# Will this change to a Trainium2 kernel pass its check?

The kernel runs 3 model parts in a row (internlm, longf, tinymoe) on the 8 cores of one Trainium2 chip. It is written with Tile and Bass and kept as a source tree under src/, which a build step joins into one file. The check builds it, runs it in the instruction-level simulator with the race detector on, and compares the outputs with a reference. The source before the change passes.

## The change

~~~diff
--- a/src/common/softmax.py
+++ b/src/common/softmax.py
@@ -3,10 +3,7 @@
     for n, score in enumerate(scores):
         low, bias, total = (small[:, m, n : n + 1] for m in range(3))
         nc.vector.reduce_max(low, score, axis=FREE, negate=True)
-        if scale == 1.0:
-            bias = low
-        else:
-            nc.vector.tensor_single_scalar(bias, low, scale, ALU.mult)
+        nc.vector.tensor_single_scalar(bias, low, scale, ALU.mult)
         nc.scalar.activation(weights[n], score, FN.Exp, bias=bias, scale=scale, accum_out=total)
 def normalize(nc, weights, small):
     for n, tile in enumerate(weights):
--- a/src/internlm/attention.py
+++ b/src/internlm/attention.py
@@ -24,11 +24,11 @@
 def weigh(k, plan, i):
     begin_weights(k, plan, i)
     end_weights(k, plan, i)
-def flip_weights(k, plan, i, engines=("dve", "act")):
+def flip_weights(k, plan, i):
     count = i + 1
     turned = plan.weightsT.take()
-    turns = k.flips if count == TILES else k.turns
-    for g, engine in enumerate(engines):
+    turns = k.pairs if count == TILES else k.turns
+    for g, engine in enumerate(("dve", "act")):
         bank = turns.take("turn", [P, count, P], BF16)
         flip(k.nc, bank, [plan.weighted[i][g][:, j, :] for j in range(count)], k.consts.ident)
         copy(k.nc, engine, turned[:, :count, g, :], bank[:])
--- a/src/internlm/output.py
+++ b/src/internlm/output.py
@@ -12,15 +12,14 @@
     return plan.y_far[:, i * FAR_COLUMNS : (i + 1) * FAR_COLUMNS]
 def own_first(plan):
     return plan.y_far[:, TILES * FAR_COLUMNS :]
-def project_near(k, plan, i):
+def project_near(k, link, plan, i):
     out = project_columns(k, k.outputs, plan, i, plan.w_near, plan.x_near[:, i, :])
     if i == 0:
         copy(k.nc, "act", own_first(plan), out[:])
         return
-    plan.own[i] = plan.y.take()
-    copy(k.nc, "act" if i == TILES - 1 else "dve", plan.own[i][:], out[:])
-def send_near(link, plan, i):
-    link.gather(plan.y_near[i][:], plan.own[i][:], "R t c -> S t R c")
+    y = plan.y.take()
+    copy(k.nc, "dve", y[:], out[:])
+    link.gather(plan.y_near[i][:], y[:], "R t c -> S t R c")
 def project_far(k, plan, i):
     out = project_columns(k, k.far, plan, i, plan.w_far, plan.x_far[:, i, :])
     copy(k.nc, "act", own_far(plan, i), out[:])
--- a/src/internlm/plan.py
+++ b/src/internlm/plan.py
@@ -46,7 +46,7 @@
         self.weightsT = s.ring("weightsT", [P, TILES, QUERIES, P], BF16, 1, "attn1")
         self.small = s.ring("small", [P, 4, QUERIES], F32, 4, "attn1")
         self.mix = s.ring("mix", [P, QUERIES, P], BF16, 3, "attn1")
-        self.scaled, self.flipped, self.projected, self.heads, self.scored, self.weighted, self.own = {}, {}, {}, {}, {}, {}, {}
+        self.scaled, self.flipped, self.projected, self.heads, self.scored, self.weighted = {}, {}, {}, {}, {}, {}
     def angles_of(self, i):
         part = next(n for n, tiles in enumerate(ANGLE_PARTS) if i in tiles)
         return [t[:, i - ANGLE_PARTS[part][0], :] for t in self.angles[part]]
--- a/src/longf/attention.py
+++ b/src/longf/attention.py
@@ -3,7 +3,7 @@
 from src.common.pe import chain, flip
 from src.common.softmax import softmax
 from src.common.types import BF16, CORES, F32, P
-from src.longf.config import HEAD, HEADS, NEAR, NEAR_TILES, TILES
+from src.longf.config import HEAD, HEADS, NEAR, NEAR_TILES, SCALE, TILES
 @dataclass(frozen=True)
 class Group:
     queries: slice
@@ -23,17 +23,18 @@
     out = k.scores.take("score2", [group.count, width], F32)
     mine = slice(h * HEAD, (h + 1) * HEAD)
     keys = plan.qkT[mine, 1, group.keys[0] * P : (group.keys[-1] + 1) * P]
-    for n, (at, mask) in enumerate(masks(k, plan, group)):
-        lhsT = k.consts.ident[: group.count, : group.count]
-        k.nc.tensor.matmul(out[:, at : at + mask.shape[-1]], lhsT=lhsT, rhs=mask[:], start=n == 0, stop=False, skip_group_check=True)
-    k.nc.tensor.matmul(out[:], lhsT=plan.qkT[mine, 0, group.queries], rhs=keys, start=False, stop=True, skip_group_check=True)
+    k.nc.tensor.matmul(out[:], lhsT=plan.qkT[mine, 0, group.queries], rhs=keys, start=True, stop=False)
+    adds = masks(k, plan, group)
+    for last, (at, mask) in enumerate(adds, 1):
+        pair = (k.consts.ident[: group.count, : group.count], mask[:])
+        chain(k.nc, out[:, at : at + mask.shape[-1]], [pair], start=False, stop=last == len(adds))
     return out
 def score_heads(k, plan, group):
     plan.scored[group] = [score(k, plan, group, h)[:] for h in range(HEADS)]
 def soften(k, plan, group):
     tiles = plan.weighted[group] = [plan.weights.take() for _ in range(HEADS)]
     flat = [t[: group.count].rearrange("t j r -> t (j r)")[:, : len(group.keys) * P] for t in tiles]
-    softmax(k.nc, flat, plan.scored[group], 1.0, plan.small.take()[: group.count])
+    softmax(k.nc, flat, plan.scored[group], SCALE, plan.small.take()[: group.count])
 def weigh(k, plan, group):
     score_heads(k, plan, group)
     soften(k, plan, group)
@@ -49,8 +50,9 @@
 def mix_values(k, plan, group, out):
     sums = k.sums.take("mix2", [P, group.count], F32)
     for h in range(HEADS):
+        at = 2 * HEADS * HEAD + h * HEAD
         turned = plan.weighted[group][h]
-        pairs = [(plan.v[:, key, h * HEAD : (h + 1) * HEAD], turned[:, n, : group.count]) for n, key in enumerate(group.keys)]
+        pairs = [(plan.qkv[:, key, at : at + HEAD], turned[:, n, : group.count]) for n, key in enumerate(group.keys)]
         chain(k.nc, sums[h * HEAD : (h + 1) * HEAD, :], pairs)
     copy(k.nc, "act", out, sums[:] if group.count == NEAR else sums[:].rearrange("e (s t) -> e s t", s=CORES))
 def owned(plan, j):
--- a/src/longf/plan.py
+++ b/src/longf/plan.py
@@ -1,7 +1,7 @@
 from src.common.arena import D
 from src.common.memory import BIASES, EARLY, GATHERED, LATE, PARTS, WEIGHTS2, WORK, WORK_END, X_OWN, Y_ALL
 from src.common.types import BF16, CORES, F32, P
-from src.longf.config import HALF, HEAD, HEADS, HIDDEN_STEPS, NEAR, NEAR_OWN, NEAR_TILES, OWN, QKV, ROWS, STEPS, TILES, TOKENS, WIDTH
+from src.longf.config import HALF, HEADS, HIDDEN_STEPS, NEAR, NEAR_OWN, NEAR_TILES, OWN, QKV, ROWS, STEPS, TILES, TOKENS, WIDTH
 class Plan:
     def __init__(self, k):
         a = k.arena
@@ -21,14 +21,13 @@
         self.weights = s.ring("weights2", [P, 3, P], BF16, 4, "attn2-crit2")
         self.weightsT = s.ring("weights2T", [P, 3, P], BF16, 4, "attn2-crit2")
         self.small = s.ring("small2", [P, 4, HEADS], F32, 4, "attn2-crit2")
-        self.v = s.take("v2", [P, TILES, HEADS * HEAD], BF16, "attn2-crit2")
-        self.qk = s.ring("qk2", [P, 2 * HEADS * HEAD], BF16, 2, "attn2-crit2")
+        self.qkv = s.take("qkv2", [P, TILES, QKV], BF16, "attn2-crit2")
         self.qkT = s.take("qk2T", [P, 2, TOKENS], BF16, "attn2-crit2")
         s = k.area(WORK, WORK_END - 1760)
         self.mix = s.take("mix2", [P, TOKENS], BF16, "attn2-ffn2")
         self.mix_all = s.take("mix2_all", [P, CORES, OWN], BF16, "attn2-ffn2")
         self.near_wide = s.ring("near_wide", [NEAR, WIDTH], BF16, 1, "crit2")
-        self.scored, self.weighted, self.flipped, self.projected = {}, {}, {}, {}
+        self.scored, self.weighted, self.flipped = {}, {}, {}
     def _near(self, k):
         s = k.area(LATE, LATE + 24_576)
         self.xT = s.ring("x2T", [P, STEPS, P], BF16, 2, "attn2-crit2")
--- a/src/longf/qkv.py
+++ b/src/longf/qkv.py
@@ -1,36 +1,15 @@
 from src.common.evac import copy
 from src.common.pe import chain, flip
-from src.common.types import ALU, BF16, F32, P
-from src.longf.config import HEAD, HEADS, QKV, ROW_QKV, ROWS, SCALE, STEPS
+from src.common.types import BF16, F32, P
+from src.longf.config import HEAD, HEADS, QKV, ROW_QKV, ROWS, STEPS
 WIDE = HEADS * HEAD
-QUERY, KEY, VALUE = range(3)
-def columns(which):
-    return slice(which * WIDE, (which + 1) * WIDE)
 def project(k, plan, j):
     out = k.sums.take("qkv2", [P, QKV], F32)
     bias = (k.consts.row(ROW_QKV, ROWS, P), plan.rows[:, 0:QKV])
     chain(k.nc, out[:], [bias, *((plan.flipped[j][:, s, :], plan.w_qkv[:, s, :]) for s in range(STEPS))])
-    plan.projected[j] = plan.qk.take()
-    copy(k.nc, "act", plan.projected[j][:], out[:, : 2 * WIDE])
-    copy(k.nc, "act", plan.v[:, j, :], out[:, columns(VALUE)])
+    copy(k.nc, "act", plan.qkv[:, j, :], out[:])
 def flip_heads(k, plan, j):
     bank = k.flips.take("flip", [P, 2, P], BF16)
-    flip(k.nc, bank, [plan.projected[j][:, columns(n)] for n in (QUERY, KEY)], k.consts.ident)
-    tokens = slice(j * P, (j + 1) * P)
-    k.nc.vector.tensor_single_scalar(plan.qkT[:, QUERY, tokens], bank[:, QUERY, :], SCALE, ALU.mult)
-    copy(k.nc, "dve", plan.qkT[:, KEY, tokens], bank[:, KEY, :])
-def project_flipped(k, plan, j, *parts):
-    out, ones, tokens = k.sums.take("qkv2", [P, len(parts), P], F32), k.consts.row(ROW_QKV, ROWS, P), slice(j * P, (j + 1) * P)
-    for n, which in enumerate(parts):
-        bias, w = plan.rows[:, columns(which)], plan.w_qkv[:, :, columns(which)]
-        steps = [(plan.flipped[j][:, s, :], w[:, s, :]) for s in range(STEPS)]
-        pairs = [(ones, bias), *steps] if which == VALUE else [(bias, ones), *((w, xT) for xT, w in steps)]
-        chain(k.nc, out[:, n, :], pairs)
-    for n, which in enumerate(parts):
-        if which == VALUE:
-            copy(k.nc, "act", plan.v[:, j, :], out[:, n, :])
-        elif which == KEY:
-            copy(k.nc, "dve", plan.qkT[:, KEY, tokens], out[:, n, :])
-        else:
-            k.nc.scalar.mul(plan.qkT[:, QUERY, tokens], out[:, n, :], SCALE)
+    flip(k.nc, bank, [plan.qkv[:, j, n * WIDE : (n + 1) * WIDE] for n in range(2)], k.consts.ident)
+    copy(k.nc, "dve", plan.qkT[:, :, j * P : (j + 1) * P], bank[:])
 
--- a/src/longf/tokens.py
+++ b/src/longf/tokens.py
@@ -1,14 +1,12 @@
 from src.common.evac import copy
 from src.common.pe import cut, flip
 from src.common.types import BF16, P
-from src.longf.config import FIRST_TILE, STEPS
+from src.longf.config import FIRST_TILE, STEPS, TILES
 def rows_of(before, j):
     return before.y_near[FIRST_TILE + j][:].rearrange("t r c -> t (r c)")
 def flip_tokens(k, plan, before, j):
     plan.flipped[j] = plan.xT.take()
-    blocks, half = cut(rows_of(before, j)), STEPS // 2
-    for h, engine in enumerate(("dve", "act")):
-        bank, mine = k.flips.take("flip", [P, half, P], BF16), slice(h * half, (h + 1) * half)
-        flip(k.nc, bank, blocks[mine], k.consts.ident)
-        copy(k.nc, engine, plan.flipped[j][:, mine, :], bank[:])
+    bank = k.flips.take("flip", [P, STEPS, P], BF16)
+    flip(k.nc, bank, cut(rows_of(before, j)), k.consts.ident)
+    copy(k.nc, "act" if j == TILES - 1 else "dve", plan.flipped[j][:], bank[:])
 
--- a/src/schedule.py
+++ b/src/schedule.py
@@ -61,10 +61,9 @@
             "weigh": lambda i: attention1.weigh(k, p, i),
             "begin_weights": lambda i: attention1.begin_weights(k, p, i),
             "end_weights": lambda i: attention1.end_weights(k, p, i),
-            "flip_weights": lambda i, *engines: attention1.flip_weights(k, p, i, engines or ("dve", "act")),
+            "flip_weights": lambda i: attention1.flip_weights(k, p, i),
             "mix": lambda i: attention1.mix_values(k, self.link, p, i),
-            "near_out": lambda i: output1.project_near(k, p, i),
-            "send_near": lambda i: output1.send_near(self.link, p, i),
+            "near_out": lambda i: output1.project_near(k, self.link, p, i),
             "far_out": lambda i: output1.project_far(k, p, i),
             "send_far": lambda: output1.send_far(self.link, p),
             "store_near": lambda *tiles: output1.store_near(k, p, tiles),
@@ -119,8 +118,6 @@
             "flip2": lambda j: tokens2.flip_tokens(k, p, self.one, j),
             "project2": lambda j: qkv2.project(k, p, j),
             "flip_heads2": lambda j: qkv2.flip_heads(k, p, j),
-            "keys2": lambda j: qkv2.project_flipped(k, p, j, qkv2.KEY, qkv2.VALUE),
-            "queries2": lambda j: qkv2.project_flipped(k, p, j, qkv2.QUERY),
             "links": lambda n: (near_links, last_links)[n](),
             "load_heads": lambda: self.load(loads2.head_loads(k, p, self.pool_core)),
             "load_biases": lambda: self.load(loads2.bias_loads(k, p, self.core)),
--- a/src/score.py
+++ b/src/score.py
@@ -19,10 +19,6 @@
 begin_weights = step("begin_weights")
 end_weights = step("end_weights")
 near_out = step("near_out")
-send_near = step("send_near")
-flip_heads2 = step("flip_heads2")
-keys2 = step("keys2")
-queries2 = step("queries2")
 far_out = step("far_out")
 send_far = step("send_far")
 store_near = step("store_near")
@@ -31,6 +27,7 @@
 near_consts = step("near_consts")
 flip2 = step("flip2")
 project2 = step("project2")
+flip_heads2 = step("flip_heads2")
 links = step("links")
 load_own = step("load_own")
 weigh2 = step("weigh2")
@@ -73,24 +70,24 @@
     project(2, 3), turn(2), stats(4), late_consts(),
     project(3, 0), flip_heads(2), flip_weights(1), project(3, 1), mix(1), weigh(2), flip(4), project(3, 2), project(3, 3),
     turn(3), flip_weights(2), project(4, 0), flip_heads(3), mix(2), weigh(3), project(4, 1), project(4, 2), project(4, 3),
-    flip_weights(3), turn(4), mix(3), near_out(1), send_near(1), flip_heads(4), begin_weights(4), near_out(2), send_near(2), end_weights(4),
-    warm(1), near_out(3), send_near(3),
+    flip_weights(3), turn(4), mix(3), near_out(1), flip_heads(4), begin_weights(4), near_out(2), end_weights(4), near_out(3),
 )
 CROSSING = (
-    links(0), near_consts(), flip2(0), warm(1), project2(0), flip2(1), warm(1), flip_heads2(0), project2(1), flip2(2), wake(4),
-    flip_heads2(1), keys2(2),
+    links(0), near_consts(), flip2(0), project2(0), flip2(1), flip_heads2(0), project2(1), flip2(2), mark(1),
+    load_lift(0, 0, after=1), flip_heads2(1), project2(2), flip_weights(4), flip_heads2(2),
 )
 LONGF = (
-    near_attend(0), wake(6), near_attend(1), near(0), flip_weights(4, "act", "act"), warm(1), near_attend(2), near_attend(3), mark_sent(1), mix(4),
-    load_lift(0, after=1), load_lift(1, 0), queries2(2), flip_rows(), weigh2(0), warm(2),
-    near(1), near_out(4), far_out(3), near(2), send_near(4), near(3), near(4), wake(8), near(5), near(6), mark_sent(2), load_lift(1, 1, after=2),
-    load_small(), far_out(2), warm(2),
-    near(7), warm(1), near(8), mark_sent(3), load_lower(0, after=3), merge_gains(), flip2(3), project2(3), load_lift(2), far_out(4),
-    flip_heads2(3), weigh2(1), near_out(0), load_own(),
+    near_attend(0), mix(4), near_attend(1), near(0), warm(2), near_attend(2), near_attend(3),
+    flip_rows(), weigh2(0), mark(2), load_small(), load_lift(0, 1, after=2), load_lift(1, after=2), near_out(4),
+    near(1), far_out(3), near(2), far_out(2), near(3), near(4), near(5), near(6),
+    weigh2(1), flip2(3), project2(3),
+    merge_gains(), near(7), near(8), mark_sent(3), load_lower(0, after=3), load_lift(2), flip_heads2(3), far_out(4), far_out(0), near_out(0),
+    load_own(),
 )
 TINYMOE = (
-    flip3(), keep3(), far_out(1), far_out(0), links(1), lift(0, 0), flip_weights2(0), mix2(0), weigh2(2), flip_weights2(1), lift(0, 1), mix2(1),
-    flip_weights2(2), weigh2(3), lift(0, 2), mix2(2), lift(0, 3), flip_weights2(3), mix2(3), own(0), load_lower(1), load_lift(3),
+    flip3(), keep3(), far_out(1), links(1), flip_weights2(0), mix2(0), weigh2(2), flip_weights2(1), lift(0, 0), mix2(1), lift(0, 1),
+    flip_weights2(2),
+    weigh2(3), mix2(2), lift(0, 2), lift(0, 3), flip_weights2(3), mix2(3), own(0), load_lower(1), load_lift(3),
     load_lower(2), lift(1, 0), scales(), send_far(), lift(1, 1), lift(1, 2), factors(), gate(0), lift(1, 3), gate(1),
     spread_norm(0), spread_norm(1), lower(0), lift(2, 0), lift(2, 1), own(1), lift(2, 2), lift(2, 3), own(2), mark_sent(6),
     load_lift(4, after=6), load_lower(3), load_lower(4), gate(2), lower(1), expert(3), own_lift(0), own_lift(1), own_lift(2),
~~~

## Review

The change reorders the score, drops send_near, keys2 and queries2, and replaces tiles v2 and qk2 with one tile qkv2. This read asks where v2, qk2 and their neighbours are taken in the plan and under which lifetimes.

~~~text
$ cat -n src/longf/plan.py | sed -n '1,63p'
1	from src.common.arena import D
2	from src.common.memory import BIASES, EARLY, GATHERED, LATE, PARTS, WEIGHTS2, WORK, WORK_END, X_OWN, Y_ALL
3	from src.common.types import BF16, CORES, F32, P
4	from src.longf.config import HALF, HEAD, HEADS, HIDDEN_STEPS, NEAR, NEAR_OWN, NEAR_TILES, OWN, QKV, ROWS, STEPS, TILES, TOKENS, WIDTH
5	class Plan:
6	    def __init__(self, k):
7	        a = k.arena
8	        s = k.area(WEIGHTS2, X_OWN)
9	        self.w_qkv = s.take("w2_qkv", [P, STEPS, QKV], BF16, "load-attn2")
10	        self.w_o = s.take("w2_o", [P, STEPS, WIDTH], BF16, "load-ffn2")
11	        self.w_up = s.take("w2_up", [P, STEPS, HIDDEN_STEPS * P], BF16, "load-ffn2")
12	        self.w_down = s.take("w2_down", [P, HIDDEN_STEPS, WIDTH], BF16, "load-ffn2")
13	        s = k.area(BIASES, WORK)
14	        self.rows = s.take("rows", [ROWS, WIDTH], BF16, "load-ffn2")
15	        self.b_up = s.take("b_up", [HIDDEN_STEPS, P], BF16, "load-ffn2")
16	        self._attention(k)
17	        self._near(k)
18	        self._own(k)
19	    def _attention(self, k):
20	        s = k.area(EARLY, LATE)
21	        self.weights = s.ring("weights2", [P, 3, P], BF16, 4, "attn2-crit2")
22	        self.weightsT = s.ring("weights2T", [P, 3, P], BF16, 4, "attn2-crit2")
23	        self.small = s.ring("small2", [P, 4, HEADS], F32, 4, "attn2-crit2")
24	        self.v = s.take("v2", [P, TILES, HEADS * HEAD], BF16, "attn2-crit2")
25	        self.qk = s.ring("qk2", [P, 2 * HEADS * HEAD], BF16, 2, "attn2-crit2")
26	        self.qkT = s.take("qk2T", [P, 2, TOKENS], BF16, "attn2-crit2")
27	        s = k.area(WORK, WORK_END - 1760)
28	        self.mix = s.take("mix2", [P, TOKENS], BF16, "attn2-ffn2")
29	        self.mix_all = s.take("mix2_all", [P, CORES, OWN], BF16, "attn2-ffn2")
30	        self.near_wide = s.ring("near_wide", [NEAR, WIDTH], BF16, 1, "crit2")
31	        self.scored, self.weighted, self.flipped, self.projected = {}, {}, {}, {}
32	    def _near(self, k):
33	        s = k.area(LATE, LATE + 24_576)
34	        self.xT = s.ring("x2T", [P, STEPS, P], BF16, 2, "attn2-crit2")
35	        self.near_mix = s.take("near_mix", [P, NEAR], BF16, "attn2-crit2")
36	        self.near_mix_all = s.take("near_mix_all", [P, CORES, NEAR], BF16, "attn2-crit2")
37	        self.near_mask = s.take("near_mask", [NEAR, NEAR_TILES * P], BF16, "attn2-crit2")
38	        self.picks = [s.take("pick", [P, NEAR], BF16, "attn2-crit2") for _ in range(2)]
39	        self.near_hidden = s.take("near_hidden", [P, HIDDEN_STEPS, NEAR], BF16, "crit2")
40	        self.near_midT = s.take("near_midT", [P, STEPS, NEAR], BF16, "crit2")
41	        self.near_parts = s.take("near_parts", [NEAR, WIDTH], BF16, "attn2-crit2")
42	        self.near_rows = s.take("near_rows", [NEAR_OWN, WIDTH], BF16, "crit2")
43	        self.near_out_rows = s.take("near_out_rows", [NEAR, WIDTH], BF16, "attn2-crit2")
44	        s = k.area(D + 1536, D + 3520)
45	        self.near_owners = s.take("near_owners", [NEAR, NEAR_OWN], BF16, "attn2-out")
46	        self.norms = s.take("norms", [P, 2, HALF], BF16, "attn2-ffn2")
47	        self.params = s.take("params", [P, 2 * STEPS + 1, 8], F32, "attn2-ffn2")
48	        s = k.area(WORK_END - 1760, WORK_END)
49	        self.scratch = s.ring("scratch2", [P, 24], F32, 2, "crit2-ffn2")
50	    def _own(self, k):
51	        s = k.area(X_OWN, Y_ALL)
52	        self.midT = s.take("mid2T", [P, STEPS, OWN], BF16, "ffn2")
53	        s = k.area(WEIGHTS2, WEIGHTS2 + 4608)
54	        self.hidden = s.take("hidden2", [P, HIDDEN_STEPS, TOKENS], BF16, "ffn2-out")
55	        self.wide = s.take("wide2", [P, HALF], BF16, "ffn2-out")
56	        self.y = s.take("y2", [P, HALF], BF16, "ffn2-out")
57	        s = k.area(WEIGHTS2 + 4608, WEIGHTS2 + 13_824)
58	        self.part = s.take("part2", [P, TILES, WIDTH], BF16, "moe")
59	        s = k.area(GATHERED + 12_288, GATHERED + 20_480)
60	        self.midT_all = s.take("mid2T_all", [P, CORES, STEPS, OWN], BF16, "attn2-ffn2")
61	        self.x_own = s.take("x2_own", [P, HALF], BF16, "attn2-ffn2")
62	        s = k.area(PARTS, BIASES)
63	        self.parts = [s.take("parts2", [P, TILES // 2, WIDTH], BF16, "ffn2") for _ in range(TILES // 2)]
~~~

This read asks which byte addresses the named areas have in src/common/memory.py.

~~~text
$ cat -n src/common/memory.py | sed -n '1,12p'
1	from src.common.arena import C, D, END
2	from src.common.program import CONSTANTS_END
3	WEIGHTS2 = CONSTANTS_END
4	X_OWN = WEIGHTS2 + 23_040
5	Y_ALL = X_OWN + 2560
6	PARTS = Y_ALL + 8192
7	BIASES = PARTS + 6144 + 1024
8	WORK = BIASES + 1792
9	WORK_END = END
10	EARLY = C
11	LATE = C + 12_288
12	GATHERED = D + 8192
~~~

This read of src/common/arena.py asks how an area is carved, how a lifetime string guards reuse and whether overlap is checked.

~~~text
$ cat -n src/common/arena.py | sed -n '1,64p'
1	from math import prod
2	from src.common.types import BYTES
3	SLOT = 36_864
4	A, B, C, D = (n * SLOT for n in range(4))
5	SMALL = 4 * SLOT
6	END = 212_800
7	BANK = 2048
8	PHASES = ("load", "attn1", "proj1", "attn2", "crit2", "ffn2", "moe", "moe2", "out")
9	def size_of(shape, dtype):
10	    return -(-prod(shape[1:]) * BYTES[dtype] // 32) * 32
11	class Arena:
12	    def __init__(self, tc, stack):
13	        self.pool = stack.enter_context(tc.sbuf_pool(name="arena", bufs=1))
14	        self.banks = stack.enter_context(tc.psum_pool(name="banks", bufs=1))
15	        self.spots = []
16	        self.count = 0
17	    def fresh(self, name):
18	        self.count += 1
19	        return f"{name}_{self.count}"
20	    def claim(self, name, at, size, life):
21	        first, last = (PHASES.index(x) for x in (life.split("-") * 2)[:2])
22	        assert at % 32 == 0 and at + size <= END, (name, at, size)
23	        for other, lo, hi, since, until in self.spots:
24	            clash = at < hi and lo < at + size and first <= until and since <= last
25	            assert not clash, f"{name} and {other} share bytes"
26	        self.spots.append((name, at, at + size, first, last))
27	    def put(self, name, shape, dtype, at):
28	        label = self.fresh(name)
29	        return self.pool.tile(list(shape), dtype, name=label, tag=label, offset=at)
30	    def sbuf(self, name, shape, dtype, at, life):
31	        self.claim(name, at, size_of(shape, dtype), life)
32	        return self.put(name, shape, dtype, at)
33	    def psum(self, name, shape, dtype, bank):
34	        assert bank + -(-prod(shape[1:]) * BYTES[dtype] // BANK) <= 8, name
35	        label = self.fresh(name)
36	        return self.banks.tile(list(shape), dtype, name=label, tag=label, offset=bank * BANK)
37	class Area:
38	    def __init__(self, arena, start, end):
39	        self.arena, self.at, self.end = arena, start, end
40	    def _room(self, name, shape, dtype, count=1):
41	        at = self.at
42	        self.at += size_of(shape, dtype) * count
43	        assert self.at <= self.end, f"{name} ends at {self.at}, past {self.end}"
44	        return at
45	    def take(self, name, shape, dtype, life):
46	        return self.arena.sbuf(name, shape, dtype, self._room(name, shape, dtype), life)
47	    def ring(self, name, shape, dtype, count, life):
48	        return Ring(self.arena, name, shape, dtype, self._room(name, shape, dtype, count), count, life)
49	class Banks:
50	    def __init__(self, arena, banks, width=1):
51	        self.arena, self.places, self.turn = arena, banks[::width], 0
52	    def take(self, name, shape, dtype):
53	        bank = self.places[self.turn % len(self.places)]
54	        self.turn += 1
55	        return self.arena.psum(name, shape, dtype, bank)
56	class Ring:
57	    def __init__(self, arena, name, shape, dtype, at, count, life):
58	        self.arena, self.name, self.shape, self.dtype, self.at, self.count, self.turn = arena, name, list(shape), dtype, at, count, 0
59	        self.size = size_of(shape, dtype)
60	        arena.claim(name, at, self.size * count, life)
61	    def take(self):
62	        at = self.at + self.size * (self.turn % self.count)
63	        self.turn += 1
64	        return self.arena.put(self.name, self.shape, self.dtype, at)
~~~

The change also reorders steps and marks. Lines of src/schedule.py are asked for marks and the near and own step bindings.

~~~text
$ cat -n src/schedule.py | sed -n '80,159p'
80	            self.connect([*(t[:] for t in arrivals), self.one.far[:, :, :]], 8, "last")
81	        group = attention2.near_group()
82	        tile = attention2.tile_group
83	        near_steps = (
84	            lambda: near.begin_projection(k, p, self.one),
85	            lambda: near.end_projection(k, p),
86	            lambda: near.norm_mid(k, p),
87	            lambda: near.flip_mid(k, p),
88	            lambda: near.lift(k, p),
89	            lambda: near.begin_lower(k, p),
90	            lambda: near.lower(k, self.link, p),
91	            lambda: near.sum_parts(k, p),
92	            lambda: near.norm_sums(k, self.link, p),
93	        )
94	        near_attention = (
95	            lambda: attention2.score_heads(k, p, group),
96	            lambda: attention2.soften(k, p, group),
97	            lambda: attention2.flip_weights(k, p, group),
98	            lambda: (attention2.mix_values(k, p, group, p.near_mix[:]), attention2.gather_near(self.link, p)),
99	        )
100	        own_steps = (
101	            lambda: attention2.scatter_own(self.link, p),
102	            lambda: own.project(k, p),
103	            lambda: own.gather_mid(k, self.link, p),
104	            lambda: own.scatter_parts(self.link, p, 0),
105	            lambda: own.scatter_parts(self.link, p, 1),
106	            lambda: own.finish(k, p),
107	            lambda: own.send(self.link, p),
108	        )
109	        return {
110	            "mark": lambda n: k.marks.pass_by(k.nc.tensor, n),
111	            "mark_sent": lambda n: k.marks.pass_by(k.nc.gpsimd, n),
112	            "hold_sends": lambda n: k.marks.hold_sends(n),
113	            "late_consts": lambda: k.consts.late(),
114	            "wake": lambda n: keep_warm(k.nc, k.flips.take("warm", [P, P], F32)[:], k.consts.ident[:], n),
115	            "warm": lambda n, bank=0: keep_warm(k.nc, k.arena.psum("warm", [P, 512], F32, bank)[:], p.w_o[:, 0, 0:512], 2 * n),
116	            "near_consts": lambda: near.constants(k, p),
117	            "flip_rows": lambda: params2.flip_rows(k, p),
118	            "spread_norm": lambda n: own.spread_norm(k, p, n),
119	            "flip2": lambda j: tokens2.flip_tokens(k, p, self.one, j),
120	            "project2": lambda j: qkv2.project(k, p, j),
121	            "flip_heads2": lambda j: qkv2.flip_heads(k, p, j),
122	            "keys2": lambda j: qkv2.project_flipped(k, p, j, qkv2.KEY, qkv2.VALUE),
123	            "queries2": lambda j: qkv2.project_flipped(k, p, j, qkv2.QUERY),
124	            "links": lambda n: (near_links, last_links)[n](),
125	            "load_heads": lambda: self.load(loads2.head_loads(k, p, self.pool_core)),
126	            "load_biases": lambda: self.load(loads2.bias_loads(k, p, self.core)),
127	            "load_rows": lambda: self.load(loads2.row_loads(k, p)),
128	            "load_own": lambda: loads2.load_own_rows(k, p, self.one),
129	            "weigh2": lambda j: attention2.weigh(k, p, tile(j)),
130	            "flip_weights2": lambda j: attention2.flip_weights(k, p, tile(j)),
131	            "mix2": lambda j: attention2.mix_values(k, p, tile(j), attention2.owned(p, j)),
132	            "near_attend": lambda n: near_attention[n](),
133	            "near": lambda n: near_steps[n](),
134	            "own": lambda n: own_steps[n](),
135	            "own_lift": lambda f: own.lift(k, p, f),
136	            "own_lower": lambda j: [own.lower(k, p, j, h) for h in range(2)],
137	        }
138	    def tinymoe(self):
139	        k, p = self.k, self.three
140	        sums, hidden = {}, {}
141	        def lift(x, *quarters):
142	            for quarter in quarters or range(4):
143	                experts3.lift(k, p, x, quarter, sums.setdefault(x, []))
144	        def gate(x):
145	            hidden[x] = experts3.gate(k, p, x, sums[x])
146	        pipeline = Pipeline(k.tc)
147	        def step(x):
148	            hidden[x] = pipeline.step(k, p, x, hidden[x - 1], self.sums)
149	        def lower(x):
150	            if x == 0:
151	                self.sums = experts3.output_banks(k)
152	            experts3.lower(k, p, x, hidden[x], self.sums)
153	        last_steps = (
154	            lambda: (output3.partial(k, p, self.sums), output3.scatter(self.link, p)),
155	            lambda: output3.finish(k, self.link, p, self.two.near_owners[:]),
156	            lambda: self.link.collect(
157	                [self.two.landed, p.landed],
158	                lambda: (own.store_output(k, self.two), output3.store(k, p)),
159	                ENGINE.SP,
~~~

Lines 109 to 137 of src/schedule.py bind mark to the tensor engine and mark_sent to gpsimd, and warm takes bank 0 unless told otherwise. The pools and marks objects come from src/common/program.py. This read asks which PSUM banks flips, pairs, turns, sums, scores, outputs and far take.

~~~text
$ cat -n src/common/program.py | sed -n '1,29p'
1	from src.common.arena import END, SMALL, Area, Arena, Banks
2	from src.common.consts import Consts
3	from src.common.order import Marks
4	from src.common.stream import Stream
5	CONSTANTS_END = SMALL + 1312
6	class Program:
7	    def __init__(self, tc, ins, outs, stack):
8	        self.tc, self.nc, self.ins, self.outs = tc, tc.nc, ins, outs
9	        self.arena = Arena(tc, stack)
10	        self.consts = Consts(self.nc, Area(self.arena, SMALL, CONSTANTS_END))
11	        self.marks = Marks(tc)
12	        self.stream = Stream(tc, self.marks)
13	        self.flips = Banks(self.arena, [0, 1])
14	        self.spread = Banks(self.arena, [2, 3, 4, 5])
15	        self.pairs = Banks(self.arena, [2, 3])
16	        self.wide = Banks(self.arena, [2, 3, 4, 5], width=2)
17	        self.turns = Banks(self.arena, [5, 4])
18	        self.mixes = Banks(self.arena, [5])
19	        self.heads = Banks(self.arena, [6, 7])
20	        self.outputs = Banks(self.arena, [7])
21	        self.far = Banks(self.arena, [6, 7])
22	        self.near = Banks(self.arena, [2, 3])
23	        self.scores = Banks(self.arena, [4, 5, 0, 1, 4, 5, 4, 5, 4, 5])
24	        self.sums = Banks(self.arena, [6, 7])
25	        self.lifts = Banks(self.arena, [2, 3, 4, 5])
26	        self.lone = Banks(self.arena, [0])
27	        self.own = Banks(self.arena, [0, 4, 5])
28	    def area(self, start=CONSTANTS_END, end=END):
29	        return Area(self.arena, start, end)
~~~

Program lines 13 to 27 give bank lists; scores rotates over ten entries and flips uses banks 0 and 1. src/common/order.py is imported for Marks by src/common/program.py line 3. This read asks how pass_by increments and whether a second mark reuses a semaphore.

~~~text
$ cat -n src/common/order.py | sed -n '1,11p'
1	class Marks:
2	    def __init__(self, tc):
3	        self.tc, self.sems = tc, {}
4	    def pass_by(self, engine, n):
5	        self.sems[n] = self.tc.alloc_semaphore(f"mark_{n}")
6	        engine.nop().then_inc(self.sems[n], 1)
7	    def hold(self, queue, n):
8	        queue.wait_ge(self.sems[n], 1)
9	    def hold_sends(self, n):
10	        with self.tc.tile_critical(name=f"hold_{n}", done={}):
11	            self.hold(self.tc.nc.gpsimd, n)
~~~

Hazards named: mix(4) between near_attend(0) and near_attend(1) may take a score bank; qkv2 bytes; tensor marks; dropped mask-first accumulation. This read asks which pools src/internlm/attention.py uses.

~~~text
$ cat -n src/internlm/attention.py | sed -n '1,41p'
1	from src.common.evac import copy
2	from src.common.pe import chain, flip
3	from src.common.softmax import exponents, normalize
4	from src.common.types import BF16, F32, P
5	from src.internlm.config import HEAD, QUERIES, SCALE, TILES
6	BANK_TILES = 4
7	def score(k, plan, i, g):
8	    ring = k.pairs if i < BANK_TILES else k.wide
9	    out = ring.take("score", [P, i + 1, P], F32)
10	    query, keys = plan.qkT[:, i, g, :], plan.qkT[:, :, QUERIES, :]
11	    for first in range(0, i + 1, BANK_TILES):
12	        last = min(first + BANK_TILES, i + 1)
13	        k.nc.tensor.matmul(out[:, first:last, :], lhsT=query, rhs=keys[:, first:last, :], start=True, stop=last <= i)
14	    chain(k.nc, out[:, i, :], [(k.consts.ident[:], k.consts.upto[:])], start=False)
15	    return out
16	def begin_weights(k, plan, i):
17	    scores = [score(k, plan, i, g)[:].rearrange("t j r -> t (j r)") for g in range(QUERIES)]
18	    tiles = plan.weighted[i] = [plan.weights.take() for _ in range(QUERIES)]
19	    flat = [t[:].rearrange("t j r -> t (j r)")[:, : (i + 1) * P] for t in tiles]
20	    plan.scored[i] = flat, plan.small.take()[:]
21	    exponents(k.nc, flat, scores, SCALE, plan.scored[i][1])
22	def end_weights(k, plan, i):
23	    normalize(k.nc, *plan.scored[i])
24	def weigh(k, plan, i):
25	    begin_weights(k, plan, i)
26	    end_weights(k, plan, i)
27	def flip_weights(k, plan, i, engines=("dve", "act")):
28	    count = i + 1
29	    turned = plan.weightsT.take()
30	    turns = k.flips if count == TILES else k.turns
31	    for g, engine in enumerate(engines):
32	        bank = turns.take("turn", [P, count, P], BF16)
33	        flip(k.nc, bank, [plan.weighted[i][g][:, j, :] for j in range(count)], k.consts.ident)
34	        copy(k.nc, engine, turned[:, :count, g, :], bank[:])
35	    plan.weighted[i] = turned
36	def mix_values(k, link, plan, i):
37	    out = (k.sums if i == TILES - 1 else k.mixes).take("mix", [HEAD, QUERIES, P], F32)
38	    chain(k.nc, out[:], [(plan.v[:, j, :], plan.weighted[i][:, j]) for j in range(i + 1)])
39	    mix = plan.mix.take()
40	    copy(k.nc, "act", mix[:], out[:])
41	    link.gather(plan.mix_all[i][:], mix[:], "R e g t -> S e R g t")
~~~

Line 37 answers that mix(4) takes k.sums, not bank 5, and lines 30 to 32 give flips or turns. This read of src/longf/attention.py asks which keys and masks each group uses and in which order the mask and score matmuls stand.

~~~text
$ cat -n src/longf/attention.py | sed -n '1,61p'
1	from dataclasses import dataclass
2	from src.common.evac import copy
3	from src.common.pe import chain, flip
4	from src.common.softmax import softmax
5	from src.common.types import BF16, CORES, F32, P
6	from src.longf.config import HEAD, HEADS, NEAR, NEAR_TILES, TILES
7	@dataclass(frozen=True)
8	class Group:
9	    queries: slice
10	    count: int
11	    keys: range
12	def near_group():
13	    return Group(slice(1, 2 * NEAR, 2), NEAR, range(NEAR_TILES))
14	def tile_group(j):
15	    return Group(slice(j * P, (j + 1) * P), P, range(max(0, j - 1), min(TILES, j + 2)))
16	def masks(k, plan, group):
17	    if group.count == NEAR:
18	        return [(0, plan.near_mask)]
19	    own = group.queries.start // P
20	    return [(n * P, k.consts.since if key < own else k.consts.upto) for n, key in enumerate(group.keys) if key != own]
21	def score(k, plan, group, h):
22	    width = len(group.keys) * P
23	    out = k.scores.take("score2", [group.count, width], F32)
24	    mine = slice(h * HEAD, (h + 1) * HEAD)
25	    keys = plan.qkT[mine, 1, group.keys[0] * P : (group.keys[-1] + 1) * P]
26	    for n, (at, mask) in enumerate(masks(k, plan, group)):
27	        lhsT = k.consts.ident[: group.count, : group.count]
28	        k.nc.tensor.matmul(out[:, at : at + mask.shape[-1]], lhsT=lhsT, rhs=mask[:], start=n == 0, stop=False, skip_group_check=True)
29	    k.nc.tensor.matmul(out[:], lhsT=plan.qkT[mine, 0, group.queries], rhs=keys, start=False, stop=True, skip_group_check=True)
30	    return out
31	def score_heads(k, plan, group):
32	    plan.scored[group] = [score(k, plan, group, h)[:] for h in range(HEADS)]
33	def soften(k, plan, group):
34	    tiles = plan.weighted[group] = [plan.weights.take() for _ in range(HEADS)]
35	    flat = [t[: group.count].rearrange("t j r -> t (j r)")[:, : len(group.keys) * P] for t in tiles]
36	    softmax(k.nc, flat, plan.scored[group], 1.0, plan.small.take()[: group.count])
37	def weigh(k, plan, group):
38	    score_heads(k, plan, group)
39	    soften(k, plan, group)
40	def flip_weights(k, plan, group):
41	    turned = []
42	    for h, engine in enumerate(("dve", "act")):
43	        bank = k.flips.take("flip", [P, len(group.keys), group.count], BF16)
44	        weights = plan.weighted[group][h]
45	        flip(k.nc, bank, [weights[: group.count, n, :] for n in range(len(group.keys))], k.consts.ident)
46	        turned.append(plan.weightsT.take())
47	        copy(k.nc, engine, turned[h][:, : len(group.keys), : group.count], bank[:])
48	    plan.weighted[group] = turned
49	def mix_values(k, plan, group, out):
50	    sums = k.sums.take("mix2", [P, group.count], F32)
51	    for h in range(HEADS):
52	        turned = plan.weighted[group][h]
53	        pairs = [(plan.v[:, key, h * HEAD : (h + 1) * HEAD], turned[:, n, : group.count]) for n, key in enumerate(group.keys)]
54	        chain(k.nc, sums[h * HEAD : (h + 1) * HEAD, :], pairs)
55	    copy(k.nc, "act", out, sums[:] if group.count == NEAR else sums[:].rearrange("e (s t) -> e s t", s=CORES))
56	def owned(plan, j):
57	    return plan.mix[:].rearrange("e (s j t) -> e s j t", s=CORES, j=TILES)[:, :, j, :]
58	def gather_near(link, plan):
59	    link.gather(plan.near_mix_all[:], plan.near_mix[:], "R e t -> S e R t")
60	def scatter_own(link, plan):
61	    link.scatter(plan.mix_all[:], plan.mix[:], "R e (S t) -> S e R t")
~~~

Scores are now unscaled with mask adds after them, so the mask values and config matter. This read of src/longf/config.py asks for TILES, NEAR, NEAR_TILES, HEADS, QKV and SCALE as sizes for the offset sums.

~~~text
$ cat -n src/longf/config.py | sed -n '1,23p'
1	TOKENS = 512
2	WIDTH = 768
3	TILES = TOKENS // 128
4	HEAD = 64
5	HEADS = 2
6	WORKERS = 6
7	STEPS = WIDTH // 128
8	QKV = 3 * HEADS * HEAD
9	HIDDEN = 3072
10	HIDDEN_STEPS = HIDDEN // 8 // 128
11	OWN = TOKENS // 8
12	ROWS_A_TILE = OWN // TILES
13	HALF = WIDTH // 2
14	SCALE = 0.125
15	EPS = 1e-5
16	WINDOW = 128
17	FIRST_TILE = 1
18	NEAR = 96
19	NEAR_TILES = 3
20	NEAR_OWN = NEAR // 8
21	NORMS = ("g_a", "b_a", "g_m", "b_m")
22	ROW_QKV, ROW_O, ROW_DOWN, ROW_NORMS = 0, 1, 2, 3
23	ROWS = ROW_NORMS + len(NORMS)
~~~

The near chain runs through src/longf/near.py with pools k.near and others. This read asks which banks stay live between near(0) and near(1), and what constants() loads for the mask.

~~~text
$ cat -n src/longf/near.py | sed -n '1,73p'
1	from src.common import rows
2	from src.common.consts import MASKED, keep
3	from src.common.evac import copy
4	from src.common.norms import row_stats, scale_and_shift, standardize
5	from src.common.pe import chain, cut, flip
6	from src.common.types import ALU, BF16, F32, FN, P
7	from src.longf.config import EPS, HALF, HIDDEN_STEPS, NEAR, NEAR_OWN, ROW_DOWN, ROW_O, ROWS, STEPS, WIDTH, WINDOW, WORKERS
8	from src.longf.params import norm_of
9	from src.longf.tokens import rows_of
10	HALVES = (slice(0, HALF), slice(HALF, WIDTH))
11	def constants(k, plan):
12	    nc = k.nc
13	    for n, pick in enumerate(plan.picks):
14	        nc.gpsimd.memset(pick[:], 1.0)
15	        keep(nc, pick[:], -2, ALU.is_equal, n * P - 1, 1, 0.0)
16	    nc.gpsimd.memset(plan.near_mask[:], 0.0)
17	    keep(nc, plan.near_mask[:], 1, ALU.is_ge, WINDOW - 1, -2, MASKED)
18	    keep(nc, plan.near_mask[:], -1, ALU.is_ge, WINDOW + 1, 2, MASKED)
19	    k.consts.spread_owners(plan.near_owners[:])
20	def half_tiles(k, name, count=NEAR):
21	    return [k.near.take(name, [count, HALF], F32) for _ in range(2)]
22	def wide_chain(k, out, pairs, start, stop, halves=(0, 1)):
23	    for h in halves:
24	        chain(k.nc, out[h][:], [(lhsT, rhs[:, HALVES[h]]) for lhsT, rhs in pairs], start=start, stop=stop)
25	def begin_projection(k, plan, before):
26	    out = plan.near_out = half_tiles(k, "near_out")
27	    bias = (k.consts.row(ROW_O, ROWS, NEAR), plan.rows[:])
28	    wide_chain(k, out, [bias, *((pick[:], rows_of(before, n)) for n, pick in enumerate(plan.picks))], True, False)
29	def end_projection(k, plan):
30	    wide_chain(k, plan.near_out, [(plan.near_mix_all[:, r, :], plan.w_o[:, r, :]) for r in range(WORKERS)], False, True)
31	def norm_rows(k, plan, out, sums):
32	    count, halves = out.shape[0], [t[:] for t in sums]
33	    scratch = plan.scratch.take()[:count]
34	    row_stats(k.nc, scratch[:, 12:14], halves, scratch[:, 0:12])
35	    standardize(k.nc, [out[:, half] for half in HALVES], halves, scratch[:, 12:14], EPS, scratch[:, 14:17], k.consts.half[:count, :])
36	def norm_mid(k, plan):
37	    plan.near_mid = plan.near_wide.take()
38	    norm_rows(k, plan, plan.near_mid[:], plan.near_out)
39	def flip_mid(k, plan):
40	    for h, engine in enumerate(("act", "dve")):
41	        bank = k.flips.take("flip", [P, STEPS // 2, NEAR], BF16)
42	        flip(k.nc, bank, cut(plan.near_mid[:, HALVES[h]]), k.consts.ident)
43	        for n in range(STEPS // 2):
44	            s = h * STEPS // 2 + n
45	            gain, bias = norm_of(plan, "a", s)
46	            scale_and_shift(k.nc, engine, plan.near_midT[:, s, :], bank[:, n, :], gain, bias)
47	def lift(k, plan):
48	    bank = k.sums.take("near_hidden", [P, HIDDEN_STEPS, NEAR], F32)
49	    ones = k.consts.ident[0:HIDDEN_STEPS, 0:HIDDEN_STEPS].unsqueeze(2).to_broadcast([HIDDEN_STEPS, HIDDEN_STEPS, NEAR])
50	    k.nc.tensor.matmul(bank[:], lhsT=plan.b_up[:], rhs=ones, start=True, stop=False)
51	    for f in range(HIDDEN_STEPS):
52	        pairs = [(plan.w_up[:, s, f * P : (f + 1) * P], plan.near_midT[:, s, :]) for s in range(STEPS)]
53	        chain(k.nc, bank[:, f, :], pairs, start=False, stop=f == HIDDEN_STEPS - 1)
54	    k.nc.scalar.activation(plan.near_hidden[:], bank[:], FN.Gelu_apprx_tanh)
55	def begin_lower(k, plan):
56	    out = plan.near_down = half_tiles(k, "near_down")
57	    wide_chain(k, out, [(k.consts.row(ROW_DOWN, ROWS, NEAR, k.consts.eighth), plan.rows[:])], True, False)
58	    for s in range(STEPS):
59	        h, n = divmod(s, STEPS // 2)
60	        chain(k.nc, out[h][:, n * P : (n + 1) * P], [(plan.near_midT[:, s, :], k.consts.eighth[:])], start=False, stop=False)
61	def lower(k, link, plan):
62	    pairs = [(plan.near_hidden[:, f, :], plan.w_down[:, f, :]) for f in range(HIDDEN_STEPS)]
63	    part = plan.near_wide.take()
64	    for h, engine in enumerate(("act", "dve")):
65	        wide_chain(k, plan.near_down, pairs, False, True, [h])
66	        copy(k.nc, engine, part[:, HALVES[h]], plan.near_down[h][:])
67	    rows.scatter(link, plan.near_parts[:], part[:])
68	def sum_parts(k, plan):
69	    plan.near_sums = half_tiles(k, "near_sum", NEAR_OWN)
70	    wide_chain(k, plan.near_sums, [(plan.near_owners[:], plan.near_parts[:])], True, True)
71	def norm_sums(k, link, plan):
72	    norm_rows(k, plan, plan.near_rows[:], plan.near_sums)
73	    rows.gather(link, plan.near_out_rows[:], plan.near_rows[:])
~~~

The diff of src/longf/attention.py shows that new tile scores start the whole width, then add masks per block, with one stop on the last block. This grep asks where the docs describe accumulation flags, start, stop and group checks.

~~~text
$ grep -rnE 'start=|stop=|[Aa]ccumulation|group check|pending' docs
(library or docs, not printed)
~~~

The grep pointed to memories/02-psum.md lines 166 to 170, on the simulator's model of PSUM and its group check. This grep asks which code takes each PSUM bank list, for banks 2 and 3 while near_out is open.

~~~text
$ grep -rnE 'k\.(flips|spread|pairs|wide|turns|mixes|heads|outputs|far|near|scores|sums|lifts|lone|own)\b|arena\.psum|MASKED|banks\.take|ring\.take' src
src/tinymoe/tokens.py:19:        bank = k.flips.take("flip", [P, SOURCE_STEPS // 2, TOKENS], BF16)
src/tinymoe/tokens.py:32:    total = k.sums.take("squares", [TOKENS, 1], F32)
src/tinymoe/tokens.py:43:    root = k.sums.take("root", [P, TOKENS], F32)
src/tinymoe/tokens.py:46:    factor = k.sums.take("factor", [P, EXPERTS, TOKENS], F32)
src/tinymoe/experts.py:6:    return [k.lifts.take("lift", [P, HIDDEN_STEPS, TOKENS], F32) for _ in range(count)]
src/tinymoe/experts.py:42:    return [k.arena.psum("down3", [TOKENS, BANK_COLUMNS], F32, bank) for bank in (1, 6, 7)][: WIDTH // BANK_COLUMNS]
src/tinymoe/output.py:13:        columns, total = slice(c * BANK_COLUMNS, (c + 1) * BANK_COLUMNS), k.arena.psum("total3", [OWN, BANK_COLUMNS], F32, bank)
src/schedule.py:114:            "wake": lambda n: keep_warm(k.nc, k.flips.take("warm", [P, P], F32)[:], k.consts.ident[:], n),
src/schedule.py:115:            "warm": lambda n, bank=0: keep_warm(k.nc, k.arena.psum("warm", [P, 512], F32, bank)[:], p.w_o[:, 0, 0:512], 2 * n),
src/internlm/tokens.py:15:        columns, bank = slice(n * size, (n + 1) * size), k.spread.take("gain", [P, size], F32)
src/internlm/tokens.py:31:        bank = k.flips.take("flip", [P, HALF, P], BF16)
src/internlm/output.py:7:    out = banks.take("proj", [P, x.shape[-1]], F32)
src/internlm/output.py:16:    out = project_columns(k, k.outputs, plan, i, plan.w_near, plan.x_near[:, i, :])
src/internlm/output.py:25:    out = project_columns(k, k.far, plan, i, plan.w_far, plan.x_far[:, i, :])
src/internlm/attention.py:8:    ring = k.pairs if i < BANK_TILES else k.wide
src/internlm/attention.py:9:    out = ring.take("score", [P, i + 1, P], F32)
src/internlm/attention.py:30:    turns = k.flips if count == TILES else k.turns
src/internlm/attention.py:37:    out = (k.sums if i == TILES - 1 else k.mixes).take("mix", [HEAD, QUERIES, P], F32)
src/internlm/qkv.py:7:        plan.projected[i] = k.heads.take("qkv", [P, QKV], F32)
src/internlm/qkv.py:34:    bank = k.flips.take("flip", [P, TURNED, P], BF16)
src/common/arena.py:55:        return self.arena.psum(name, shape, dtype, bank)
src/common/consts.py:2:MASKED = -(2.0**100)
src/common/consts.py:25:        keep(nc, self.upto[:], -1, ALU.is_ge, 0, 1, MASKED)
src/common/consts.py:32:        keep(self.nc, self.since[:], 1, ALU.is_ge, 0, -1, MASKED)
src/longf/params.py:8:    bank = k.flips.take("flip", [P, BLOCKS, 8], BF16)
src/longf/tokens.py:11:        bank, mine = k.flips.take("flip", [P, half, P], BF16), slice(h * half, (h + 1) * half)
src/longf/near.py:2:from src.common.consts import MASKED, keep
src/longf/near.py:17:    keep(nc, plan.near_mask[:], 1, ALU.is_ge, WINDOW - 1, -2, MASKED)
src/longf/near.py:18:    keep(nc, plan.near_mask[:], -1, ALU.is_ge, WINDOW + 1, 2, MASKED)
src/longf/near.py:21:    return [k.near.take(name, [count, HALF], F32) for _ in range(2)]
src/longf/near.py:41:        bank = k.flips.take("flip", [P, STEPS // 2, NEAR], BF16)
src/longf/near.py:48:    bank = k.sums.take("near_hidden", [P, HIDDEN_STEPS, NEAR], F32)
src/longf/own.py:25:    out = k.lone.take("out2", [P, HALF], F32)
src/longf/own.py:34:    bank = k.lone.take("flip", [P, BLOCKS, P], BF16)
src/longf/own.py:42:    out = k.sums.take("spread", [P, HALF], F32)
src/longf/own.py:48:    bank = k.own.take("hidden2", [P, TOKENS], F32)
src/longf/own.py:54:    bank = k.own.take("down2", [P, HALF], F32)
src/longf/own.py:62:    bank = k.lone.take("rows", [P, HALF], F32)
src/longf/attention.py:23:    out = k.scores.take("score2", [group.count, width], F32)
src/longf/attention.py:43:        bank = k.flips.take("flip", [P, len(group.keys), group.count], BF16)
(44 lines in all)
~~~

The grep shows k.near as the taker of banks 2 and 3 in longf and consts.py line 2 sets MASKED to minus 2 to the power 100, so the scaled mask stays large. Does the changed kernel pass the check? The collective library and build.py stayed unread.

## Verdict

1. The change replaces v2 and qk2 with one qkv2 tile, scales in softmax, adds masks last, merges near_out with its send and reorders steps.
2. Bytes: EARLY holds 3072+3072+128+3072+2048=11392 of 12288 (longf/plan.py 20-26), so it fits.
3. Score groups: the full-width start opens the bank and the last mask stops it; 02-psum.md 166-170 allows this, and internlm/attention.py 13-14 has the same form. MASKED is -2^100 (consts.py 2), so SCALE leaves it large.
4. Banks: near_out holds 2 and 3 from near(0) until norm_mid in near(2) has read it. mix(4) and far_out(3) use 6/7, weigh2(0) uses 0/1, near_out(4) uses 7; flip_weights(4) takes pairs 2/3 before near(0).
5. Rings: x2T, weights2 and weights2T slots are read before reuse. weigh2(1) needs tiles 0-2 (longf/attention.py 15), turned earlier.
6. Marks: each of 1, 2, 3 and 6 has one increment, issued before its hold (order.py 4-8).
7. Open: the collective's waits and the tensor nop were not read in lib/. This weighs most; the sends have the same order on each core, so it likely holds.

Forecast: passes.

## The check

~~~text
tile_stack_internlm_longf_tinymoe.py: 40 modules, 1518 lines
Relative error of output 0 in the simulator: 3.708e-03
Relative error of output 1 in the simulator: 6.815e-03
Relative error of output 2 in the simulator: 7.680e-03
1 passed
~~~

## What the pass rests on

The run passed all three outputs. Since flip_weights(4) now takes k.pairs on banks 2 and 3, the bank list of near(0), its place before near(0) is a candidate guard. Which lines of the changed score hold flip_weights(4) and near(0)?

~~~text
$ cat -n src/score.py | sed -n '72,88p'
72	    turn(3), flip_weights(2), project(4, 0), flip_heads(3), mix(2), weigh(3), project(4, 1), project(4, 2), project(4, 3),
73	    flip_weights(3), turn(4), mix(3), near_out(1), flip_heads(4), begin_weights(4), near_out(2), end_weights(4), near_out(3),
74	)
75	CROSSING = (
76	    links(0), near_consts(), flip2(0), project2(0), flip2(1), flip_heads2(0), project2(1), flip2(2), mark(1),
77	    load_lift(0, 0, after=1), flip_heads2(1), project2(2), flip_weights(4), flip_heads2(2),
78	)
79	LONGF = (
80	    near_attend(0), mix(4), near_attend(1), near(0), warm(2), near_attend(2), near_attend(3),
81	    flip_rows(), weigh2(0), mark(2), load_small(), load_lift(0, 1, after=2), load_lift(1, after=2), near_out(4),
82	    near(1), far_out(3), near(2), far_out(2), near(3), near(4), near(5), near(6),
83	    weigh2(1), flip2(3), project2(3),
84	    merge_gains(), near(7), near(8), mark_sent(3), load_lower(0, after=3), load_lift(2), flip_heads2(3), far_out(4), far_out(0), near_out(0),
85	    load_own(),
86	)
87	TINYMOE = (
88	    flip3(), keep3(), far_out(1), links(1), flip_weights2(0), mix2(0), weigh2(2), flip_weights2(1), lift(0, 0), mix2(1), lift(0, 1),
~~~

Lines 77 and 80 hold the answer: flip_weights(4) stands in CROSSING, and near(0) comes later in LONGF. The trial puts near(0) just before flip_weights(4) and leaves the bank lists alone. Does the kernel still build when near_out opens first on banks 2 and 3?

The change sends flip_weights(4) to k.pairs, whose banks 2 and 3 are also the banks of k.near. It is safe because flip_weights(4) evacuates both turn tiles before near(0) opens near_out there. With near(0) first, the first transpose into a turn tile must wait for the last use of near_out, which norm_mid makes in near(2), after the matmuls of near(1). Those matmuls stand behind the transpose on the tensor engine, whose order is fixed, so the build should find a cycle.

~~~diff
--- a/src/score.py
+++ b/src/score.py
@@ -74,10 +74,10 @@
 )
 CROSSING = (
     links(0), near_consts(), flip2(0), project2(0), flip2(1), flip_heads2(0), project2(1), flip2(2), mark(1),
-    load_lift(0, 0, after=1), flip_heads2(1), project2(2), flip_weights(4), flip_heads2(2),
+    load_lift(0, 0, after=1), flip_heads2(1), project2(2), near(0), flip_weights(4), flip_heads2(2),
 )
 LONGF = (
-    near_attend(0), mix(4), near_attend(1), near(0), warm(2), near_attend(2), near_attend(3),
+    near_attend(0), mix(4), near_attend(1), warm(2), near_attend(2), near_attend(3),
     flip_rows(), weigh2(0), mark(2), load_small(), load_lift(0, 1, after=2), load_lift(1, after=2), near_out(4),
     near(1), far_out(3), near(2), far_out(2), near(3), near(4), near(5), near(6),
     weigh2(1), flip2(3), project2(3),
~~~

A deadlock at the build is likely: Tile's scheduler should report a wait for the tile slot of a turn tile on bank 2 or 3, held by near_out, and the 8 cores should never run.

~~~text
tile_stack_internlm_longf_tinymoe.py: 40 modules, 1518 lines
E   concourse.bass_interp.DeadlockException: Deadlock detected!
E   Tile turn_225_1171 (needed by I-1172, InstMatmult from src/common/pe.py:10) is waiting for a slot of tag 'turn_225' (without tag= or offset=, a tile's tag is its name) of pool 'banks' (bufs=1); live tiles on the bytes of that tag's free slots: near_out_222_1162.
E   If tiles on the same bytes must be live at the same time, give one of them other bytes, for example with offset= or a larger ring window.
Core 0 deadlocked waiting for tile slot turn_225_1171 (space=PSUM, bytes=262144, tag=Some("turn_225_banks_100")) in I-1172
(cores stuck: [0]; every core's waits and its program are in check.log)
1 failed
~~~

## Why

In the changed src/score.py, flip_weights(4) stands in CROSSING and near(0) follows in LONGF. The change moves the turn tiles of flip_weights(4) to k.pairs, banks 2 and 3, which k.near also uses for near_out. Each turn tile is copied out inside flip_weights, ahead of near(0), and this passed. With near(0) first, Tile's scheduler stopped the build: turn_225_1171 waited for bytes on which near_out_222_1162 was live, and near(1) and near(2), which still use near_out, stood later in the score. That run bears out this order alone; the qkv2 tile, marks and moved loads were not isolated.

On shared banks, copying the turn tiles out before near(0) held and opening near_out first failed; the source before the change has near(0) first and held with the turn tiles on banks 0 and 1.

Read before the verdict: src/longf/plan.py:1-63, src/common/memory.py:1-12, src/common/arena.py:1-64, src/schedule.py:80-159, src/common/program.py:1-29, src/common/order.py:1-11, src/internlm/attention.py:1-41, src/longf/attention.py:1-61, src/longf/config.py:1-23, src/longf/near.py:1-73.
